# Will this change to a Trainium2 kernel pass its check?

The kernel runs 3 model parts in a row (whispe, codegen350, persimmon) on the 8 cores of one Trainium2 chip. It is written with Tile and Bass and kept as a source tree under src/, which a build step joins into one file. The check builds it, runs it in the instruction-level simulator with the race detector on, and compares the outputs with a reference. The source before the change passes.

## The change

~~~diff
--- a/src/common/banks.py
+++ b/src/common/banks.py
@@ -9,7 +9,7 @@
     "w.up": (2, 2), "w.down": (2, 4, 0, 2), "w.total": (0, 0), "w.down_trail": (2, 4),
     "c.turn": 2, "c.project": 3, "c.swap": 3, "c.values": 5,
     "c.up": (0, 2), "c.attend": {"s": (4, 5), "st": (4, 5), "av": 6, "row": 6},
-    "c.down": (4, 2, 0, 2), "c.total": (0, 6),
+    "c.down": (4, 2, 0, 2), "c.total": (0, 0),
     "p.turn": 4, "p.up": 0, "p.down": (4, 6, 0, 2), "p.total": (4, 6),
 }
 class Banks:
--- a/src/common/ffn.py
+++ b/src/common/ffn.py
@@ -16,17 +16,20 @@
         for first in range(0, self.hid.shape[1], group):
             ps = [k.banks.f32(f"{self.name}{i}", self.bank + first // per + i) for i in range(group // per)]
             at = [ps[i // per][:, 0, n * (i % per) : n * (i % per + 1)] for i in range(group)]
-            for kb in range(blocks):
-                if self.before and first == 0:
+            order = [(kb, i) for kb in range(blocks) for i in range(group)]
+            if first:
+                order = [(kb, i) for i in range(group) for kb in range(blocks)]
+            for kb, i in order:
+                if self.before and first == 0 and i == 0:
                     self.before(kb)
-                for i, m in enumerate(range(first, first + group)):
-                    k.nc.tensor.matmul(
-                        at[i], lhsT=self.w[:, kb, PARTS * m : PARTS * (m + 1)], rhs=h[:, :, kb, :],
-                        start=kb == 0 and i % per == 0, stop=kb == blocks - 1, skip_group_check=per > 1,
-                    )
-                    if kb == blocks - 1 and i % per == per - 1:
-                        self.ready += [(m - d, at[i - d]) for d in reversed(range(per))]
-                    yield
+                m = first + i
+                k.nc.tensor.matmul(
+                    at[i], lhsT=self.w[:, kb, PARTS * m : PARTS * (m + 1)], rhs=h[:, :, kb, :],
+                    start=kb == 0 and i % per == 0, stop=kb == blocks - 1, skip_group_check=per > 1,
+                )
+                if kb == blocks - 1 and i % per == per - 1:
+                    self.ready += [(m - d, at[i - d]) for d in reversed(range(per))]
+                yield
     def step(self, count):
         for _ in range(count):
             next(self.products, None)
--- a/src/persimmon/ffn_up.py
+++ b/src/persimmon/ffn_up.py
@@ -9,18 +9,21 @@
 def run(k):
     nc, z, split = k.nc, hidden(k, "e.h1", 32), "p (s j t) -> p s j t"
     relu, hid = k.take("p.relu"), [k.take(f"p.hid{i}") for i in range(2)]
-    for first in range(0, 8, 4):
-        ps = [k.banks.f32("p_up", PLAN["p.up"] + first // 2 + i) for i in range(2)]
-        at = [ps[i // 2][:, 0, 256 * (i % 2) : 256 * (i % 2 + 1)] for i in range(4)]
+    def product(ps, kb, m):
+        k.live["p.arrived"] = nc.tensor.matmul(
+            ps[:, 0, 256 * (m % 2) : 256 * (m % 2 + 1)], lhsT=block(k, 0, kb)[:, PARTS * m : PARTS * (m + 1)],
+            rhs=z[:, :, kb, :], start=kb == 0 and m % 2 == 0, stop=kb == 7, skip_group_check=True,
+        )
+    def square(ps, m):
+        pre, r = ps[:, 0, 256 * (m % 2) : 256 * (m % 2 + 1)], relu[:, m % 2, :].rearrange(split, s=8, t=SLICE)
+        nc.scalar.activation(out=r, in_=pre.rearrange(split, s=8, t=SLICE), func=ACT.Relu, bias=k["p.bias"][:, m : m + 1])
+        own = hid[m // 4][:, m % 4, :].rearrange("p (j s t) -> p s j t", s=8, t=SLICE)
+        nc.vector.tensor_tensor(out=own, in0=r, in1=r, op=ALU.mult)
+    for tiles in (range(4), range(4, 6), range(6, 8)):
+        ps = {m: k.banks.f32("p_up", PLAN["p.up"] + m // 2) for m in tiles[::2]}
         for kb in range(8):
-            for i in range(4):
-                m = first + i
-                k.live["p.arrived"] = nc.tensor.matmul(
-                    at[i], lhsT=block(k, 0, kb)[:, PARTS * m : PARTS * (m + 1)], rhs=z[:, :, kb, :],
-                    start=kb == 0 and i % 2 == 0, stop=kb == 7, skip_group_check=True,
-                )
-        for i in range(4):
-            m, r = first + i, relu[:, i % 2, :].rearrange(split, s=8, t=SLICE)
-            nc.scalar.activation(out=r, in_=at[i].rearrange(split, s=8, t=SLICE), func=ACT.Relu, bias=k["p.bias"][:, m : m + 1])
-            nc.vector.tensor_tensor(out=hid[m // 4][:, m % 4, :].rearrange("p (j s t) -> p s j t", s=8, t=SLICE), in0=r, in1=r, op=ALU.mult)
+            for m in tiles:
+                product(ps[m - m % 2], kb, m)
+        for m in tiles:
+            square(ps[m - m % 2], m)
 
--- a/src/schedule.py
+++ b/src/schedule.py
@@ -105,7 +105,7 @@
     p_fold.weights(k, (6, 7, 0))
     w_hand.store(k, w.LEAD)
     c_attend.prepare(k)
-    k.take_rows("c.y", c.MINE.stop)
+    k.take_rows("c.y", 0)
     fold.step(8)
     add_constant = fold.turn()
     warm(k, PLAN["w.warm"], 12)
@@ -148,13 +148,13 @@
     p_fold.weights(k, (1,))
     add_constant()
     p_up.run(k)
+    w_hand.to_output(k, w.TRAIL, TRAIL, k["p.arrived"])
+    c_hand.to_output(k, c.LEAD, C_LEAD, k["p.arrived"])
+    p_down.run(k)
+    p_finish.run(k, 0)
     c_hand.total(k, c.TRAIL, C_TRAIL, PLAN["c.total"][1])
     c_hand.store(k, c.TRAIL)
     c_hand.to_rank0(k, c.TRAIL)
-    w_hand.to_output(k, w.TRAIL, TRAIL, k["p.arrived"])
-    c_hand.to_output(k, c.LEAD, C_LEAD, k["p.arrived"])
     c_hand.to_output(k, c.TRAIL, C_TRAIL)
-    p_down.run(k)
-    for half in range(2):
-        p_finish.run(k, half)
+    p_finish.run(k, 1)
 
~~~

## Review

The diff reorders calls in src/schedule.py, moves take_rows("c.y") from c.MINE.stop to 0 and moves the second c.total bank to 0. In what order do the calls around both schedule hunks stand?

~~~text
$ cat -n src/schedule.py | sed -n '88,160p'
88	    k.stream.run_behind(p_plan.DOWN_LOADS[:2], k["w.arrived0"])
89	    w_out.keep(k, w.TRAIL)
90	    w_down.run(k, LEAD, PLAN["w.down"])
91	    for j in LEAD:
92	        w_down.send(k, j)
93	    trail.step(32)
94	    k.take("p.scaled")
95	    p_fold.weights(k, range(2, 6))
96	    trail.store()
97	    k.nc.scalar.preload_act_table_set(EXP_SET)
98	    k.take_rows("w.y", w.MINE)
99	    w_hand.total(k, w.LEAD, LEAD, PLAN["w.total"][0])
100	    c_norm.norm(k)
101	    w_down.run(k, TRAIL, PLAN["w.down_trail"])
102	    c_norm.send(k, PLAN["c.turn"])
103	def second_layer(k):
104	    fold = k.fold
105	    p_fold.weights(k, (6, 7, 0))
106	    w_hand.store(k, w.LEAD)
107	    c_attend.prepare(k)
108	    k.take_rows("c.y", c.MINE.stop)
109	    fold.step(8)
110	    add_constant = fold.turn()
111	    warm(k, PLAN["w.warm"], 12)
112	    c_qkv.project(k, PLAN["c.project"])
113	    k.stream.run_behind(p_plan.DOWN_LOADS[2:], k["c.arrived"])
114	    for j in TRAIL:
115	        w_down.send(k, j, k["c.arrived"])
116	    w_hand.to_rank0(k, w.LEAD)
117	    w_hand.to_output(k, w.LEAD, LEAD)
118	    lead, trail = (c_up.start(k, rows, bank) for rows, bank in zip((c.LEAD, c.TRAIL), PLAN["c.up"]))
119	    lead.step(4)
120	    c_qkv.turns(k, PLAN["c.swap"], lambda: lead.step(10))
121	    c_qkv.values(k, PLAN["c.values"])
122	    c_attend.maxima(k, 1, lambda: lead.step(4))
123	    c_attend.max_row(k, 1, nothing)
124	    c_attend.weights(k, 1, lambda: trail.step(3))
125	    c_attend.values(k, 1)
126	    trail.step(32)
127	    lead.store()
128	    trail.store()
129	    k.nc.scalar.preload_act_table_set(EXP_SET)
130	    c_attend.maxima(k, 0, nothing)
131	    c_down.run(k, 2)
132	    c_attend.max_row(k, 0, nothing)
133	    c_attend.weights(k, 0, nothing)
134	    c_down.run(k, 3)
135	    c_attend.values(k, 0)
136	    w_hand.total(k, w.TRAIL, TRAIL, PLAN["w.total"][1])
137	    w_hand.store(k, w.TRAIL)
138	    w_hand.to_rank0(k, w.TRAIL)
139	    c_hand.total(k, c.LEAD, C_LEAD, PLAN["c.total"][0])
140	    return add_constant
141	def third_layer(k, add_constant):
142	    p_norm.norm(k)
143	    c_down.run(k, 0)
144	    p_norm.send(k, PLAN["p.turn"])
145	    c_down.run(k, 1)
146	    c_hand.store(k, c.LEAD)
147	    c_hand.to_rank0(k, c.LEAD)
148	    p_fold.weights(k, (1,))
149	    add_constant()
150	    p_up.run(k)
151	    c_hand.total(k, c.TRAIL, C_TRAIL, PLAN["c.total"][1])
152	    c_hand.store(k, c.TRAIL)
153	    c_hand.to_rank0(k, c.TRAIL)
154	    w_hand.to_output(k, w.TRAIL, TRAIL, k["p.arrived"])
155	    c_hand.to_output(k, c.LEAD, C_LEAD, k["p.arrived"])
156	    c_hand.to_output(k, c.TRAIL, C_TRAIL)
157	    p_down.run(k)
158	    for half in range(2):
159	        p_finish.run(k, half)
~~~

The old order is w_hand.store/to_rank0 TRAIL, then p_up, c.TRAIL total, store, to_rank0, then the outputs, p_down and finish. The calls total, store, to_rank0, to_output and take_rows come from those lines: where in src/ are they defined, and where do "c.y" and "c.total" occur?

~~~text
$ grep -rnE 'def (total|store|to_rank0|to_output|take_rows|take|f32|run_behind)\b|take_rows|c\.y|c\.total|w_hand|c_hand|p\.arrived|class ' src
src/schedule.py:5:from src.codegen350 import hand_over as c_hand
src/schedule.py:24:from src.whispe import hand_over as w_hand
src/schedule.py:43:    for one in (w_qkv.load, w_out.load, w_hand.load, c_norm.load, c_hand.load, p_finish.load):
src/schedule.py:52:    k.take_rows("w.xl", w.MINE)
src/schedule.py:98:    k.take_rows("w.y", w.MINE)
src/schedule.py:99:    w_hand.total(k, w.LEAD, LEAD, PLAN["w.total"][0])
src/schedule.py:106:    w_hand.store(k, w.LEAD)
src/schedule.py:108:    k.take_rows("c.y", c.MINE.stop)
src/schedule.py:116:    w_hand.to_rank0(k, w.LEAD)
src/schedule.py:117:    w_hand.to_output(k, w.LEAD, LEAD)
src/schedule.py:136:    w_hand.total(k, w.TRAIL, TRAIL, PLAN["w.total"][1])
src/schedule.py:137:    w_hand.store(k, w.TRAIL)
src/schedule.py:138:    w_hand.to_rank0(k, w.TRAIL)
src/schedule.py:139:    c_hand.total(k, c.LEAD, C_LEAD, PLAN["c.total"][0])
src/schedule.py:146:    c_hand.store(k, c.LEAD)
src/schedule.py:147:    c_hand.to_rank0(k, c.LEAD)
src/schedule.py:151:    c_hand.total(k, c.TRAIL, C_TRAIL, PLAN["c.total"][1])
src/schedule.py:152:    c_hand.store(k, c.TRAIL)
src/schedule.py:153:    c_hand.to_rank0(k, c.TRAIL)
src/schedule.py:154:    w_hand.to_output(k, w.TRAIL, TRAIL, k["p.arrived"])
src/schedule.py:155:    c_hand.to_output(k, c.LEAD, C_LEAD, k["p.arrived"])
src/schedule.py:156:    c_hand.to_output(k, c.TRAIL, C_TRAIL)
src/common/kit.py:3:class Kit:
src/common/kit.py:17:    def take(self, name):
src/common/kit.py:20:    def take_rows(self, name, used):
src/common/arena.py:6:class Buffer:
src/common/arena.py:35:class Arena:
src/common/arena.py:40:    def take(self, name):
src/common/banks.py:12:    "c.down": (4, 2, 0, 2), "c.total": (0, 6),
src/common/banks.py:15:class Banks:
src/common/banks.py:18:    def f32(self, name, bank, count=1, parts=PARTS):
src/common/stream.py:5:class Load:
src/common/stream.py:9:class Stream:
src/common/stream.py:13:    def run_behind(self, loads, earlier):
src/common/consts.py:5:class Consts:
src/common/finish.py:23:def store(k, box, out, first, tiles, after=None, last=False):
src/common/attention.py:6:class Attention:
src/common/ffn.py:7:class Up:
src/common/ffn.py:33:    def store(self):
src/common/exchange.py:3:class Exchange:
(63 lines in all)
~~~

The grep did not show the definitions of total, store, to_rank0 and to_output in hand_over, but showed take_rows at src/common/kit.py:20 and a store at src/common/finish.py:23. Which engines send in the functions in src/common/finish.py, a file named by that grep?

~~~text
$ cat -n src/common/finish.py | sed -n '1,60p'
1	from src.common.banks import WIDE
2	from src.common.order import behind
3	from src.common.params import add_row
4	from src.common.types import SLICE
5	ROW = 2048
6	def send_partial(k, got, part, after=None):
7	    k.exchange.scatter(got, part, "R (S t) c -> S (R t) c", after)
8	def reduce_rows(k, pair, parts, rows, bias, residuals, at=0):
9	    nc, sel, last = k.nc, k.consts.select, len(parts) - 1
10	    halves = [(slice(512 * n, 512 * (n + 1)), ps[rows, 0, :]) for n, ps in enumerate(pair)]
11	    for wide, out in halves:
12	        add_row(k, out, bias, slice(at + wide.start, at + wide.stop), start=True, stop=False)
13	        for one in residuals:
14	            nc.tensor.matmul(out, lhsT=k.consts.ident[:, rows], rhs=one[:, wide], start=False, stop=False)
15	    for i, (j, got) in enumerate(parts):
16	        for wide, out in halves:
17	            nc.tensor.matmul(out, lhsT=sel[:, j, rows], rhs=got[:, wide], start=False, stop=i == last)
18	def collect(k, box, rows):
19	    k.exchange.gather(box[:, :, :], rows, "R p c -> S R p c")
20	def copy_rows(k, out, pair, rows):
21	    k.nc.vector.tensor_copy(out=out[rows, :WIDE], in_=pair[0][rows, 0, :])
22	    k.nc.scalar.copy(out=out[rows, WIDE:], in_=pair[1][rows, 0, :])
23	def store(k, box, out, first, tiles, after=None, last=False):
24	    view = out.rearrange("(j r t) c -> j t r c", r=8, t=SLICE)
25	    for i in range(tiles):
26	        rows = box[:, i * SLICE : (i + 1) * SLICE, :].rearrange("r t c -> t r c")
27	        queue = (k.nc.sync, k.nc.scalar)[i % 2 if last else 0]
28	        dma = queue.dma_start(out=view[first + i], in_=rows, max_dma_last_dim=ROW)
29	        if after is not None:
30	            behind(k, dma, after, "keeps the queues free for an exchange")
~~~

The grep gave take_rows at src/common/kit.py:20 without its body. What does its second argument, changed from c.MINE.stop to 0 by the diff, set?

~~~text
$ cat -n src/common/kit.py | sed -n '1,50p'
1	from dataclasses import dataclass, field
2	@dataclass
3	class Kit:
4	    tc: object
5	    nc: object
6	    ins: dict
7	    outs: list
8	    arena: object
9	    banks: object
10	    small: object
11	    stream: object = None
12	    exchange: object = None
13	    pipeline: object = None
14	    fold: object = None
15	    consts: object = None
16	    live: dict = field(default_factory=dict)
17	    def take(self, name):
18	        self.live[name] = self.arena.take(name)
19	        return self.live[name]
20	    def take_rows(self, name, used):
21	        tile = self.take(name)
22	        self.nc.vector.memset(tile[used:, :], 0.0)
23	        return tile
24	    def __getitem__(self, name):
25	        return self.live[name]
26	    def local_rows(self, tile, source, tiles):
27	        from concourse import bass
28	        pid = self.nc.sync.partition_id()
29	        view = source.rearrange("(j s t) n -> j s t n", s=8, t=16)
30	        for j in range(tiles):
31	            self.nc.sync.dma_start(out=tile[16 * j : 16 * (j + 1), :], in_=view[j, bass.ds(pid, 1), :, :].rearrange("o t n -> (o t) n"))
~~~

finish.py lines 23-30 send output on k.nc.sync, and on scalar too when last is set; kit.py line 22 zeroes c.y from row 0 on. What do total, store, to_rank0 and to_output in codegen350/hand_over.py read and write?

~~~text
$ grep -rnE . src/codegen350/hand_over.py
1:from src.common.finish import collect, copy_rows, reduce_rows
2:from src.common.finish import store as store_rows
3:from src.common.landing import partial
4:from src.common.params import row
5:def load(k, group):
6:    row(k, "c.bdn", k.ins["codegen350_b_down"], group)
7:def total(k, rows, tiles, bank):
8:    k.live[f"c.total{rows.start}"] = pair = k.banks.pair("c_sum", bank)
9:    reduce_rows(k, pair, [(j, partial(k, "e.got", 1024 * j, 1024)) for j in tiles], rows, "c.bdn", (k["w.y"],))
10:def store(k, rows):
11:    copy_rows(k, k["c.y"], k[f"c.total{rows.start}"], rows)
12:def to_rank0(k, rows):
13:    collect(k, k[f"e.c{rows.start}"], k["c.y"][rows, :])
14:def to_output(k, rows, tiles, after=None):
15:    store_rows(k, k[f"e.c{rows.start}"], k.outs[1], tiles.start, len(tiles), after)
~~~

In which phases does the memory plan of the codegen350 package, beside hand_over, keep the c tiles?

~~~text
$ cat -n src/codegen350/plan.py | sed -n '1,60p'
1	from src.common.arena import Buffer
2	from src.common.stream import Load, blocked, tall, whole
3	from src.common.types import AXES, BF16
4	SHARDS = {
5	    "codegen350_w_q": (None, AXES), "codegen350_w_k": (None, AXES), "codegen350_w_v": (None, AXES),
6	    "codegen350_w_o": (AXES, None), "codegen350_w_up": (None, AXES), "codegen350_b_up": (AXES,),
7	    "codegen350_w_down": (AXES, None),
8	}
9	WEIGHTS = [
10	    Buffer("c.wq", (128, 8, 128), BF16, "start", "c.qkv"),
11	    Buffer("c.wk", (128, 8, 128), BF16, "start", "c.qkv"),
12	    Buffer("c.wv", (128, 8, 128), BF16, "start", "c.qkv"),
13	    Buffer("c.wo", (128, 1024), BF16, "start", "c.late"),
14	    Buffer("c.wup", (128, 8, 512), BF16, "start", "c.late"),
15	    Buffer("c.wdn", (128, 4, 1024), BF16, "start", "c.late"),
16	    Buffer("c.cos", (128, 512), BF16, "start", "c.qkv"),
17	    Buffer("c.sin", (128, 512), BF16, "start", "c.qkv"),
18	]
19	WORK = [
20	    Buffer("c.angle", (128, 2, 4, 16), BF16, "start", "w.attend"),
21	    Buffer("c.wide", (128, 2, 4, 128), BF16, "w.attend", "w.attend"),
22	    Buffer("c.z", (64, 1024), BF16, "c.norm", "c.norm"),
23	    Buffer("c.hl", (128, 8, 64), BF16, "c.norm", "c.attend"),
24	    Buffer("c.raw", (128, 3, 512), BF16, "c.qkv", "c.qkv"),
25	    Buffer("c.turn", (128, 4, 512), BF16, "c.qkv", "c.qkv"),
26	    Buffer("c.q", (128, 2, 512), BF16, "w.late", "c.late"),
27	    Buffer("c.k", (128, 2, 512), BF16, "w.late", "c.late"),
28	    Buffer("c.v", (128, 2, 4, 128), BF16, "w.late", "c.late"),
29	    Buffer("c.p", (128, 2, 2, 4, 256), BF16, "c.attend", "c.late"),
30	    *(Buffer(f"c.mix{i}", (128, 256), BF16, "c.attend", "c.late") for i in range(2)),
31	    *(Buffer(f"c.hid{i}", (128, 4, 256), BF16, "c.attend", "c.late") for i in range(2)),
32	    *(Buffer(f"c.part{j}", (128, 1024), BF16, "c.down", "c.late") for j in range(4)),
33	    Buffer("c.y", (128, 1024), BF16, "w.late", "p.finish"),
34	]
35	LOADS = [
36	    Load("c.wq", whole, blocked("codegen350_w_q")),
37	    Load("c.wk", whole, blocked("codegen350_w_k")),
38	    Load("c.wv", whole, blocked("codegen350_w_v")),
39	    Load("c.wup", whole, blocked("codegen350_w_up")),
40	    Load("c.wo", whole, lambda ins: ins["codegen350_w_o"][:, :]),
41	    Load("c.wdn", whole, tall("codegen350_w_down")),
42	]
~~~

codegen350/hand_over.py line 9 reads e.got through partial, w.y and c.bdn; plan.py line 33 keeps c.y from w.late to p.finish. The total now comes later, so: which phases have e.got and w.y?

~~~text
$ grep -rnE '"e\.|e\.(got|c|w|p)|Landing|"w\.y"|f"c\.part|bdn|MINE|^(C_)?(LEAD|TRAIL)|C_TRAIL|C_LEAD|PHASES' src
src/schedule.py:33:LEAD, TRAIL = range(4), range(4, 6)
src/schedule.py:34:C_LEAD, C_TRAIL = range(2, 4), range(2)
src/schedule.py:52:    k.take_rows("w.xl", w.MINE)
src/schedule.py:77:    w_out.send(k, w.LEAD, turn_lead, "e.h0", "w.hl0")
src/schedule.py:82:    lead, trail = (w_up.start(k, *x) for x in ((w.LEAD, "e.h0", PLAN["w.up"][0], 2), (w.TRAIL, "e.h1", PLAN["w.up"][1], 4)))
src/schedule.py:86:    w_out.send(k, w.TRAIL, turn_trail, "e.h1", "w.hl1", shared=False)
src/schedule.py:98:    k.take_rows("w.y", w.MINE)
src/schedule.py:108:    k.take_rows("c.y", c.MINE.stop)
src/schedule.py:139:    c_hand.total(k, c.LEAD, C_LEAD, PLAN["c.total"][0])
src/schedule.py:151:    c_hand.total(k, c.TRAIL, C_TRAIL, PLAN["c.total"][1])
src/schedule.py:155:    c_hand.to_output(k, c.LEAD, C_LEAD, k["p.arrived"])
src/schedule.py:156:    c_hand.to_output(k, c.TRAIL, C_TRAIL)
src/common/params.py:3:    "p.bdn": (0, 0), "w.bo": (32, 0), "w.bdn": (32, 1024), "c.bdn": (64, 0), "w.bv": (64, 1024),
src/common/landing.py:4:    Buffer("e.mix", (128, 768), BF16, "start", "end"),
src/common/landing.py:5:    Buffer("e.h0", (128, 4096), BF16, "start", "end"),
src/common/landing.py:6:    Buffer("e.h1", (128, 2048), BF16, "start", "end"),
src/common/landing.py:7:    Buffer("e.got", (128, 6144), BF16, "start", "end"),
src/common/landing.py:10:    "e.w0": (8, 64, 1024), "e.w64": (8, 32, 1024), "e.c32": (8, 32, 1024), "e.c0": (8, 32, 1024),
src/common/landing.py:11:    "e.p0": (8, 32, 1024), "e.p1": (8, 32, 1024),
src/common/landing.py:21:    return k["e.mix"][:, 8 * lo : 8 * hi].rearrange("p (r c) -> p r c", r=8)
src/common/exchange.py:11:        self.handle.wait_inc(sem, inc, acquire=[dst])
src/whispe/ffn_down.py:6:    send_partial(k, k["e.got"][:, 1024 * j : 1024 * (j + 1)], k[f"w.part{j}"][:], after)
src/whispe/ffn_up.py:5:from src.whispe.config import HIDDEN
src/whispe/config.py:4:LEAD = slice(0, 64)
src/whispe/config.py:5:TRAIL = slice(64, 96)
src/whispe/config.py:6:MINE = 96
src/whispe/norm_in.py:6:from src.whispe.config import TILES
src/whispe/hand_over.py:6:    row(k, "w.bdn", k.ins["whispe_b_down"], group)
src/whispe/hand_over.py:9:    parts = [(j, partial(k, "e.got", 1024 * j, 1024)) for j in tiles]
src/whispe/hand_over.py:10:    reduce_rows(k, pair, parts, rows, "w.bdn", (k["w.hi"], k["w.lo"]))
src/whispe/hand_over.py:12:    copy_rows(k, k["w.y"], k[f"w.total{rows.start}"], rows)
src/whispe/hand_over.py:14:    collect(k, k[f"e.w{rows.start}"], k["w.y"][rows, :])
src/whispe/hand_over.py:16:    store_rows(k, k[f"e.w{rows.start}"], k.outs[0], tiles.start, len(tiles), after)
src/whispe/plan.py:34:    Buffer("w.y", (128, 1024), BF16, "w.hand", "c.late"),
src/whispe/out_proj.py:6:from src.whispe.config import MINE
src/whispe/out_proj.py:14:        k.take_rows(name, MINE)
src/whispe/attend.py:6:from src.whispe.config import LEAD, TOKENS, TRAIL
src/persimmon/down.py:14:        send_partial(k, k["e.got"][:, at : at + 1024], k[f"p.part{turn}"][:])
src/persimmon/ffn_up.py:10:    nc, z, split = k.nc, hidden(k, "e.h1", 32), "p (s j t) -> p s j t"
src/persimmon/norm_in.py:16:    own, to = k.take("p.zl"), hidden(k, "e.h1", 32)
(61 lines in all)
~~~

common/banks.py holds the c.total banks changed by the diff: how do Banks.f32 and Banks.pair map a bank to slots, and which plan entries use banks 0 and 1?

~~~text
$ cat -n src/common/banks.py | sed -n '1,50p'
1	from src.common.types import BF16, F32, PARTS
2	BANK = 2048
3	WIDE = 512
4	PLAN = {
5	    "w.turn": (4, 5, 6, 7), "w.k": 0, "w.q": 2, "w.v": (6, 7),
6	    "w.attend": {"s": (0, 2), "st": (4, 5), "av": 6, "row": 7},
7	    "w.angle": 6, "w.warm": 5, "p.row": 6,
8	    "w.out": (2, 0), "w.turn2": (4, 2),
9	    "w.up": (2, 2), "w.down": (2, 4, 0, 2), "w.total": (0, 0), "w.down_trail": (2, 4),
10	    "c.turn": 2, "c.project": 3, "c.swap": 3, "c.values": 5,
11	    "c.up": (0, 2), "c.attend": {"s": (4, 5), "st": (4, 5), "av": 6, "row": 6},
12	    "c.down": (4, 2, 0, 2), "c.total": (0, 6),
13	    "p.turn": 4, "p.up": 0, "p.down": (4, 6, 0, 2), "p.total": (4, 6),
14	}
15	class Banks:
16	    def __init__(self, pool):
17	        self.pool = pool
18	    def f32(self, name, bank, count=1, parts=PARTS):
19	        assert 0 <= bank and bank + count <= 8
20	        return self.pool.tile([parts, count, WIDE], F32, offset=bank * BANK, name=name)
21	    def pair(self, name, bank):
22	        return [self.f32(f"{name}{n}", bank + n) for n in range(2)]
23	    def bf16(self, name, bank, shape):
24	        return self.pool.tile(list(shape), BF16, offset=bank * BANK, name=name)
~~~

PLAN["c.total"][1] pairs banks 6 and 7 before and 0 and 1 now; w.y ends at c.late, and persimmon/down.py line 14 sends into e.got at a column "at". Which columns are these and in which order?

~~~text
$ grep -rnE '^(from src|import|def|    |[A-Z])' src/persimmon
src/persimmon/down.py:1:from src.common.banks import PLAN
src/persimmon/down.py:2:from src.common.finish import send_partial
src/persimmon/down.py:3:from src.persimmon.config import FIRST_COLUMN, TILES
src/persimmon/down.py:4:TURNS = [(j, half) for half in range(2) for j in range(TILES)]
src/persimmon/down.py:5:def run(k):
src/persimmon/down.py:6:    jobs = []
src/persimmon/down.py:7:    for turn, (j, half) in enumerate(TURNS):
src/persimmon/down.py:8:        cols = slice(1024 * half, 1024 * (half + 1))
src/persimmon/down.py:9:        pairs = [(k[f"p.hid{m // 4}"][:, m % 4, :], k[f"p.wdn{m // 2}"][:, m % 2, cols]) for m in range(8)]
src/persimmon/down.py:10:        jobs.append((PLAN["p.down"][turn], pairs, j, k.take(f"p.part{turn}")))
src/persimmon/down.py:11:    k.pipeline.run("p_down", [k["p.hid0"], k["p.hid1"], *(k[f"p.wdn{i}"] for i in range(4))], jobs)
src/persimmon/down.py:12:    for turn in range(len(TURNS)):
src/persimmon/down.py:13:        at = FIRST_COLUMN + 1024 * turn
src/persimmon/down.py:14:        send_partial(k, k["e.got"][:, at : at + 1024], k[f"p.part{turn}"][:])
src/persimmon/ffn_up.py:1:from src.common.banks import PLAN
src/persimmon/ffn_up.py:2:from src.common.landing import hidden
src/persimmon/ffn_up.py:3:from src.common.params import tall_columns
src/persimmon/ffn_up.py:4:from src.common.types import ACT, ALU, PARTS, SLICE
src/persimmon/ffn_up.py:5:from src.persimmon.config import HIDDEN
src/persimmon/ffn_up.py:6:from src.persimmon.fold import block
src/persimmon/ffn_up.py:7:def load(k):
src/persimmon/ffn_up.py:8:    tall_columns(k, "p.bup", k.ins["persimmon_b_up"], HIDDEN // 128)
src/persimmon/ffn_up.py:9:def run(k):
src/persimmon/ffn_up.py:10:    nc, z, split = k.nc, hidden(k, "e.h1", 32), "p (s j t) -> p s j t"
src/persimmon/ffn_up.py:11:    relu, hid = k.take("p.relu"), [k.take(f"p.hid{i}") for i in range(2)]
src/persimmon/ffn_up.py:12:    for first in range(0, 8, 4):
src/persimmon/ffn_up.py:13:        ps = [k.banks.f32("p_up", PLAN["p.up"] + first // 2 + i) for i in range(2)]
src/persimmon/ffn_up.py:14:        at = [ps[i // 2][:, 0, 256 * (i % 2) : 256 * (i % 2 + 1)] for i in range(4)]
src/persimmon/ffn_up.py:15:        for kb in range(8):
src/persimmon/ffn_up.py:16:            for i in range(4):
src/persimmon/ffn_up.py:17:                m = first + i
src/persimmon/ffn_up.py:18:                k.live["p.arrived"] = nc.tensor.matmul(
src/persimmon/ffn_up.py:19:                    at[i], lhsT=block(k, 0, kb)[:, PARTS * m : PARTS * (m + 1)], rhs=z[:, :, kb, :],
src/persimmon/ffn_up.py:20:                    start=kb == 0 and i % 2 == 0, stop=kb == 7, skip_group_check=True,
src/persimmon/ffn_up.py:21:                )
src/persimmon/ffn_up.py:22:        for i in range(4):
src/persimmon/ffn_up.py:23:            m, r = first + i, relu[:, i % 2, :].rearrange(split, s=8, t=SLICE)
src/persimmon/ffn_up.py:24:            nc.scalar.activation(out=r, in_=at[i].rearrange(split, s=8, t=SLICE), func=ACT.Relu, bias=k["p.bias"][:, m : m + 1])
src/persimmon/ffn_up.py:25:            nc.vector.tensor_tensor(out=hid[m // 4][:, m % 4, :].rearrange("p (j s t) -> p s j t", s=8, t=SLICE), in0=r, in1=r, op=ALU.mult)
src/persimmon/config.py:1:TOKENS = 256
(142 lines in all)
~~~

The read of src/common/banks.py showed that f32 and pair ask a pool for a tile at the fixed offset bank times 2048. landing.py was named for e.got: how does partial cut e.got, and where do the e.c and e.p boxes lie?

~~~text
$ cat -n src/common/landing.py | sed -n '1,40p'
1	from src.common.arena import Buffer
2	from src.common.types import BF16
3	BUFFERS = [
4	    Buffer("e.mix", (128, 768), BF16, "start", "end"),
5	    Buffer("e.h0", (128, 4096), BF16, "start", "end"),
6	    Buffer("e.h1", (128, 2048), BF16, "start", "end"),
7	    Buffer("e.got", (128, 6144), BF16, "start", "end"),
8	]
9	BOXES = {
10	    "e.w0": (8, 64, 1024), "e.w64": (8, 32, 1024), "e.c32": (8, 32, 1024), "e.c0": (8, 32, 1024),
11	    "e.p0": (8, 32, 1024), "e.p1": (8, 32, 1024),
12	}
13	SENDS = 30
14	def allocate(k):
15	    for b in BUFFERS:
16	        k.take(b.name)
17	    for name, shape in BOXES.items():
18	        k.live[name] = k.nc.dram_tensor(name.replace(".", "_"), list(shape), BF16, addr_space="Shared")
19	    return [k[b.name][:] for b in BUFFERS] + [k[name][:, :, :] for name in BOXES]
20	def mixed(k, lo, hi):
21	    return k["e.mix"][:, 8 * lo : 8 * hi].rearrange("p (r c) -> p r c", r=8)
22	def hidden(k, name, rows):
23	    return k[name][:, : 64 * rows].rearrange("p (r b c) -> p r b c", r=8, b=8)
24	def partial(k, name, at, width):
25	    return k[name][:, at : at + width]
~~~

hand_over.py line 9 and landing.py lines 24-25 give c tiles 0 and 1 columns 0-2047 of e.got, and landing.py line 18 gives separate DRAM boxes; FIRST_COLUMN's value and persimmon/finish.py were not shown. w.y and c.y are open too: which column and rows does persimmon take, who else reads c.y, and which p tiles start after c.late?

~~~text
$ grep -rnE 'FIRST_COLUMN =|MINE( =|,)|^(LEAD|TRAIL) =|Buffer\(f?"p\.|"c\.late", *"p|"c\.y"|reduce_rows\(k|k\.exchange\.|p\.total|TILES =|slice\(32|c\.MINE|PHASE|phases|\.index\(' src
src/schedule.py:31:    "c.attend", "c.up", "c.down", "w.last", "c.hand", "p.norm", "c.late", "p.up", "p.down", "p.finish", "end",
src/schedule.py:108:    k.take_rows("c.y", c.MINE.stop)
src/common/banks.py:13:    "p.turn": 4, "p.up": 0, "p.down": (4, 6, 0, 2), "p.total": (4, 6),
src/common/finish.py:7:    k.exchange.scatter(got, part, "R (S t) c -> S (R t) c", after)
src/common/finish.py:8:def reduce_rows(k, pair, parts, rows, bias, residuals, at=0):
src/common/finish.py:19:    k.exchange.gather(box[:, :, :], rows, "R p c -> S R p c")
src/whispe/config.py:2:TILES = TOKENS // 128
src/whispe/config.py:4:LEAD = slice(0, 64)
src/whispe/config.py:5:TRAIL = slice(64, 96)
src/whispe/config.py:6:MINE = 96
src/whispe/hand_over.py:10:    reduce_rows(k, pair, parts, rows, "w.bdn", (k["w.hi"], k["w.lo"]))
src/whispe/out_proj.py:29:    turn_rows(k, "w_turn2", bank, own, k["w.z"], rows, lambda half: k.exchange.gather_blocks(to, own[:], half))
src/whispe/attend.py:22:    k.exchange.scatter(mixed(k, rows.start, rows.stop), src, "R p (S c) -> S p R c")
src/persimmon/config.py:2:TILES = TOKENS // 128
src/persimmon/config.py:6:FIRST_COLUMN = 2048
src/persimmon/config.py:7:ROWS = slice(32, 64)
src/persimmon/norm_in.py:17:    turn_rows(k, "p_turn", bank, own, k["p.z"], ROWS, lambda half: k.exchange.gather_blocks(to, own[:], half))
src/persimmon/plan.py:6:    *(Buffer(f"p.wup{i}", (128, 4, 1024), BF16, "w.qkv", "p.up") for i in range(4)),
src/persimmon/plan.py:7:    *(Buffer(f"p.wdn{i}", (128, 2, 2048), BF16, ("w.up", "c.qkv")[i // 2], "p.down") for i in range(4)),
src/persimmon/plan.py:10:    Buffer("p.z", (64, 1024), BF16, "p.norm", "p.norm"),
src/persimmon/plan.py:11:    Buffer("p.zl", (128, 8, 32), BF16, "p.norm", "p.up"),
src/persimmon/plan.py:12:    Buffer("p.row", (1, 1024), F32, "w.late", "c.qkv"),
src/persimmon/plan.py:13:    Buffer("p.scaled", (128, 2, 1024), BF16, "w.up", "c.hand"),
src/persimmon/plan.py:14:    Buffer("p.relu", (128, 2, 256), F32, "p.up", "p.up"),
src/persimmon/plan.py:15:    *(Buffer(f"p.hid{i}", (128, 4, 256), BF16, "p.up", "p.down") for i in range(2)),
src/persimmon/plan.py:16:    *(Buffer(f"p.part{i}", (128, 1024), BF16, "p.down", "p.finish") for i in range(4)),
src/persimmon/plan.py:17:    Buffer("p.y", (64, 2048), BF16, "p.down", "p.finish"),
src/persimmon/finish.py:10:    cols, pair = slice(1024 * half, 1024 * (half + 1)), k.banks.pair("p_sum", PLAN["p.total"][half])
src/persimmon/finish.py:12:    reduce_rows(k, pair, parts, ROWS, "p.bdn", (k["c.y"],), cols.start)
src/build.py:112:            self.edit(n.lineno, line.index(n.name.encode(), line.index(b"class " if isinstance(n, ast.ClassDef) else b"def ", n.col_offset) + 4), n.name, self.prefix + n.name)
src/codegen350/config.py:2:TILES = TOKENS // 128
src/codegen350/config.py:3:MINE = slice(0, 64)
src/codegen350/config.py:4:LEAD = slice(32, 64)
src/codegen350/config.py:5:TRAIL = slice(0, 32)
src/codegen350/norm_in.py:13:    turn_rows(k, "c_turn", bank, own, k["c.z"], MINE, lambda half: k.exchange.gather_blocks(to, own[:], half))
src/codegen350/hand_over.py:9:    reduce_rows(k, pair, [(j, partial(k, "e.got", 1024 * j, 1024)) for j in tiles], rows, "c.bdn", (k["w.y"],))
src/codegen350/hand_over.py:11:    copy_rows(k, k["c.y"], k[f"c.total{rows.start}"], rows)
src/codegen350/hand_over.py:13:    collect(k, k[f"e.c{rows.start}"], k["c.y"][rows, :])
src/codegen350/plan.py:33:    Buffer("c.y", (128, 1024), BF16, "w.late", "p.finish"),
~~~

persimmon/config.py line 6 puts the p parts at column 2048 and up; persimmon/finish.py line 12 reads c.y with ROWS 32-63, the rows of c.LEAD. w.y ends at c.late, yet the moved total reads it after p.part0-3 are taken. How does the arena place and release buffers?

~~~text
$ cat -n src/common/arena.py | sed -n '1,75p'
1	from dataclasses import dataclass
2	from concourse import mybir
3	ALIGN = 64
4	LIMIT = 190 * 1024
5	@dataclass(frozen=True)
6	class Buffer:
7	    name: str
8	    shape: tuple
9	    dtype: object
10	    born: str
11	    dies: str
12	    @property
13	    def size(self):
14	        n = 4 if self.dtype == mybir.dt.float32 else 2
15	        for d in self.shape[1:]:
16	            n *= d
17	        return -(-n // ALIGN) * ALIGN
18	def pack(buffers, stages):
19	    at = {s: i for i, s in enumerate(stages)}
20	    placed, where = [], {}
21	    for b in buffers:
22	        lo, hi = at[b.born], at[b.dies]
23	        assert lo <= hi, f"{b.name} dies before it is born"
24	        busy = sorted((o, o + s) for o, s, l, h in placed if l <= hi and lo <= h)
25	        spot = 0
26	        for start, end in busy:
27	            if start - spot >= b.size:
28	                break
29	            spot = max(spot, end)
30	        assert spot + b.size <= LIMIT, f"{b.name}: no room at {spot} for {b.size} bytes"
31	        assert b.name not in where, f"{b.name} is listed twice"
32	        placed.append((spot, b.size, lo, hi))
33	        where[b.name] = spot
34	    return where
35	class Arena:
36	    def __init__(self, pool, buffers, stages):
37	        self.pool = pool
38	        self.buffers = {b.name: b for b in buffers}
39	        self.where = pack(buffers, stages)
40	    def take(self, name):
41	        b = self.buffers[name]
42	        return self.pool.tile(list(b.shape), b.dtype, offset=self.where[name], name=name.replace(".", "_"))
~~~

arena.py lines 18-34 let buffers share bytes when their phases do not meet, by first fit; it does not show the offsets of w.y, p.part and p.y, so that hazard stays open. The c.y hazard is closed by kit.py line 22. Does the check confirm that the late codegen350 total is harmless?

## Verdict

1. The change moves the c.TRAIL total, store and to_rank0 behind p_finish.run(k, 0), zeroes c.y from row 0, moves the total to banks 0-1 and reorders the up products. 2. persimmon/finish.py line 12 passes c.y as residual; common/finish.py line 14 multiplies all 128 partitions by ident[:, rows]. ROWS is 32-63, the rows of c.LEAD, stored at schedule.py line 146. Rows 0-31 were filled by the TRAIL store before; in half 0 they are now the zeros of kit.py line 22, so they add nothing and are not unwritten. The later copy into them is likely ordered by Tile. 3. The total reads e.got columns 0-2047; persimmon sends from FIRST_COLUMN 2048 up, so no peer overwrites them. 4. Banks 4-7 belong to p.total; p.down also uses 0 and 2, before the total in the new order. Slot release by Tile was not read and is likely the guard. 5. In Up, each bank keeps one start, at kb 0 of its first product, and ready is filled at the last product of the bank; p_up keeps banks 0-3. 6. Open: w.y dies at c.late (whispe/plan.py line 34), while p.part and p.y are born at p.down. Overlap under arena.py lines 18-34 could make half 0 wait for w.y, whose reader stands behind it on the tensor engine: a deadlock. The offsets were not read; this weighs most, but overlap is judged less likely than not. Verdict: passes.

Forecast: passes.

## The check

~~~text
tile_stack_whispe_codegen350_persimmon.py: 43 modules, 1362 lines
Relative error of output 0 in the simulator: 3.462e-03
Relative error of output 1 in the simulator: 4.902e-03
Relative error of output 2 in the simulator: 5.746e-03
1 passed
~~~

## What the pass rests on

The changed kernel passed, so the open overlap of w.y with the p tiles did not make it fail, though why was not shown. The zeroing of c.y from row 0 is the guard that the diff itself added for rows 0-31. Does the check fail when only that line goes back to c.MINE.stop?

The memset from row 0 of c.y fills rows 0-31 before p_finish half 0 reads the tile. common/finish.py line 14 multiplies all 128 partitions of c.y by the identity columns of rows 32-63, so the matmul reads rows 0-31 although their weights are zero. The TRAIL store that fills these rows now stands after half 0. With the memset starting at c.MINE.stop, which is 64, rows 0-31 are unwritten at that read, and the kernel should fail with a bad read.

~~~diff
--- a/src/schedule.py
+++ b/src/schedule.py
@@ -105,7 +105,7 @@
     p_fold.weights(k, (6, 7, 0))
     w_hand.store(k, w.LEAD)
     c_attend.prepare(k)
-    k.take_rows("c.y", 0)
+    k.take_rows("c.y", c.MINE.stop)
     fold.step(8)
     add_constant = fold.turn()
     warm(k, PLAN["w.warm"], 12)
~~~

The build likely passes, and the simulator should stop with a bad read of c_y: bytes in rows 0-31 that are uninitialized or last written through another tensor, read by the residual matmul of half 0.

~~~text
tile_stack_whispe_codegen350_persimmon.py: 43 modules, 1362 lines
E   concourse.bass_interp.WorkerFailure: Worker process crashed during simulation: 1 (exit code 1), 2 (exit code 1), 3 (exit code 1), 4 (exit code 1), 5 (exit code 1), 6 (exit code 1), 7 (exit code 1), 8 (exit code 1)
E   Worker 1 raised RuntimeError: Attempt to read data for sbuf tensor c_y_1227 (id: 110) accessed memory that's potentially conflicting with
E     - w_p_223 (debug: Some(OpDebugInfo(OpDebugInfoData { op_name: None, tensorizer_id: None, filename: Some("tile_stack_whispe_codegen350_persimmon.py"), lineno: Some(45), bass_funcname: Some("common_arena__Arena.take"), kernel_name: Some("test_tile_stack_whispe_codegen350_persimmon:timed_kernel"), 
E    [len(self.mem_ids) = 144]
E   caused by RuntimeError: in instruction I-1885: OpDebugInfo(OpDebugInfoData { op_name: None, tensorizer_id: None, filename: Some("tile_stack_whispe_codegen350_persimmon.py"), lineno: Some(495), bass_funcname: Some("common_finish__reduce_rows"), kernel_name: Some("test_tile_stack_whispe_codegen350_persimmon:timed_kernel"), 
E   (The other workers' errors are in this exception's `raised`, and on stderr.)
1 failed
~~~

## Why

In src/schedule.py the changed kernel runs p_finish half 0 before the c.TRAIL store that fills rows 0-31 of c.y. The residual matmul in src/common/finish.py, line 14, takes c.y with all its partitions, though it sums into rows 32-63. The memset in take_rows, now from row 0, writes rows 0-31 first. With its start back at 64, all 8 workers crashed; worker 1 reported a read of c_y in reduce_rows, with bytes potentially conflicting with w_p. The runs do not isolate the c.total banks, the reordered up products or the placement of w.y against p.part and p.y.

In these runs, half 0 of p_finish held where the rows of c.y outside its output had been written earlier, by memset or store, and failed where rows 0-31 had neither.

Read before the verdict: src/schedule.py:88-160, src/common/finish.py:1-60, src/common/kit.py:1-50, src/codegen350/plan.py:1-60, src/common/banks.py:1-50, src/common/landing.py:1-40, src/common/arena.py:1-75.
